# Will this change to a Trainium2 kernel pass its check?

The kernel runs 3 model parts in a row (tinyllama, hgrn, minicpm2) on the 8 cores of one Trainium2 chip. It is written with Tile and Bass and kept as a source tree under src/, which a build step joins into one file. The check builds it, runs it in the instruction-level simulator with the race detector on, and compares the outputs with a reference. The source before the change passes.

## The change

~~~diff
--- a/src/common/stream.py
+++ b/src/common/stream.py
@@ -1,6 +1,6 @@
 from concourse import mybir
 from src.common.ctx import BF16
-RING = 3
+RING = 6
 class Load:
     def __init__(self, name, first, last, pieces, aside=False):
         self.name, self.first, self.last, self.pieces, self.aside = name, first, last, pieces, aside
--- a/src/hgrn/plan.py
+++ b/src/hgrn/plan.py
@@ -10,9 +10,9 @@
     ("z", 256, "gatesA", "mix", 6), ("z_fullA", 2048, "upA", "proj2"), ("z_halfA", 2304, "upA", "proj2"),
     ("z_fullB", 2048, "upA", "proj2"), ("z_halfB", 2304, "upA", "proj2"), ("z_fullT", 384, "upA", "tail"), ("z_halfT", 448, "upA", "tail"),
     ("z_fullD", 1664, "upA", "mix"), ("z_halfD", 1888, "upA", "mix"),
-    ("xn2", 1024, "proj2", "up3", 4), ("xg2", 512, "proj2", "mix", 4), ("xg2_allA", 4096, "upA", "tail"), ("xg2_allB", 4096, "upA", "scores"),
+    ("xn2", 1024, "gatesA", "up3", 4), ("xg2", 512, "gatesA", "mix", 4), ("xg2_allA", 4096, "upA", "tail"), ("xg2_allB", 4096, "upA", "scores"),
     ("xg2_allT", 768, "upA", "tail"), ("xg2_allD", 3328, "qkv3", "proj3"),
-    ("row4", 512, "proj2", "proj3", 4), ("hid2", 1024, "proj2", "up3", 4),
+    ("row4", 512, "gatesB", "proj3", 4), ("hid2", 1024, "gatesB", "up3", 4),
     ("part2", 4096, "tail", "up3", 3), ("part2T", 768, "tail", "up3"),
     ("recv2A", 4096, "upA", "up3"), ("recv2T", 768, "upA", "qkv3"), ("recv2B", 4096, "qkv3", "up3"), ("recv2D", 3328, "qkv3", "up3"),
     ("y1", 1536, "proj2", "fin3"), ("landing", 4096, "qkv3", "fin3"), ("x3", 100, "proj2", "up3"), ("x3_all", 832, "upA", "qkv3"),
@@ -29,7 +29,7 @@
     Load("wg2", "proj", "gatesB", by_ktiles(KT, 640, 2, lambda ins: [(0, ins["hgrn_w_f"]), (256, ins["hgrn_w_u"]), (448, ins["hgrn_w_y"])])),
     Load("wp2", "proj", "mix", rows_192("hgrn_w_o_own")),
     Load("wgu2", "downB", "proj3", _gate_up),
-    Load("wd2", "gatesB", "up3", by_ktiles(4, 1536, 1, lambda ins: [(0, ins["hgrn_w_mdown"])])),
+    Load("wd2", "downB", "up3", by_ktiles(4, 1536, 1, lambda ins: [(0, ins["hgrn_w_mdown"])])),
 ]
 def join_ends(cx):
     for t in cx.stream.arrived["wg2"]:
--- a/src/minicpm2/plan.py
+++ b/src/minicpm2/plan.py
@@ -27,7 +27,7 @@
     return [(t[:], ins["minicpm2_w_down"].rearrange("(k p) n -> p k n", p=120))]
 LOADS = [
     Load("k_past", "downB", "proj2", _past("minicpm2_k_past")),
-    Load("wq3", "gatesB", "qkv3", by_ktiles(KT, 320, 4, lambda ins: [(at, ins["minicpm2_w_" + x]) for at, x in ((0, "q"), (192, "k"), (256, "v"))])),
+    Load("wq3", "tail", "qkv3", by_ktiles(KT, 320, 4, lambda ins: [(at, ins["minicpm2_w_" + x]) for at, x in ((0, "q"), (192, "k"), (256, "v"))])),
     Load("v_past", "tail", "mix", _past("minicpm2_v_past")),
     Load("wp3", "tail", "proj3", rows_192("minicpm2_w_o_own")),
     Load("wgu3", "qkv3", "up3", by_ktiles(KT, 960, 1, lambda ins: [(0, ins["minicpm2_w_gate"]), (480, ins["minicpm2_w_up"])])),
--- a/src/schedule.py
+++ b/src/schedule.py
@@ -14,10 +14,10 @@
 GROUPS = (
     ("mixA", "mixB", "xg1A", "xg1 sums A", "mixC", "xg1B", "xg1 sums B", "xg1C", "xg1 sums C"),
     (
-        "part1A", "y0gA", "y0g sums A", "part1B", "part1C", "y0gB", "y0g sums B", "zA", "y0gC", "y0g sums C", "zB", "zT",
-        "xg2A", "xg2 sums A", "xg2T", "xg2 sums T", "xg2B", "xg2 sums B", "zD", "part2T", "part2A", "x3",
+        "part1A", "y0gA", "y0g sums A", "part1B", "part1C", "y0gB", "y0g sums B", "zA", "y0gC", "y0g sums C", "xg2A",
+        "xg2 sums A", "zB", "zT", "xg2T", "xg2 sums T", "xg2B", "xg2 sums B", "zD", "part2T", "part2A", "x3",
     ),
-    ("y0", "xg2D", "xg2 sums D", "m", "part2B", "x4", "part2D", "y1AB", "y2", "y1C"),
+    ("xg2D", "xg2 sums D", "m", "y0", "x4", "part2B", "part2D", "y2", "y1AB", "y1C"),
 )
 UP, DOWN = (6, 0, 1, 2), (3, 4, 5)
 ORDERED = {getattr(mybir.EngineType, e) for e in ("PE", "Activation", "DVE", "Pool", "SP")}
@@ -35,15 +35,17 @@
         with tc.manual_schedule(engines=ORDERED):
             start(cx)
             tinyllama(cx)
-            minicpm2(cx, *hgrn(cx))
+            minicpm2(cx, hgrn(cx))
             cx.exchange.finish()
 def start(cx):
     consts.warm(cx)
     consts.identity(cx, "ident", BF16)
     consts.identity(cx, "ident32", F32)
     inputs.load(cx)
-    cx.stream.feed("vec_rows", "wo1", "x_own", "own_rows", "bias_o")
-    cx.stream.feed("wgu1", count=5)
+    cx.stream.feed("vec_rows", "wo1")
+    cx.stream.feed("wgu1", count=4)
+    cx.stream.feed("x_own", "own_rows", "bias_o")
+    cx.stream.feed("wgu1", count=3)
     cx.exchange = Exchange(cx, [[(name, EXCHANGES[name]) for name in group] for group in GROUPS])
 def tinyllama(cx):
     consts.build(cx)
@@ -55,7 +57,7 @@
     gates.prepare(cx)
     a, b, c = (project1.run(cx, chunk, n) for n, chunk in enumerate(ALL))
     cx.stream.hold(some(a, 1))
-    cx.stream.feed("wgu1", count=3)
+    cx.stream.feed("wgu1", count=2)
     go(a, woven)
     some(b, 3)
     up, scale = mlp1.up_by_rows(cx, A, (3, 4, 5)), mlp1.row(cx, A)
@@ -64,26 +66,26 @@
     go(b)
     some(up, 6)
     some(scale, 1)
-    some(c, 3)
+    some(up, 3)
     go(scale)
+    scale = mlp1.row(cx, B)
     some(up, 2)
-    go(c)
-    scale = mlp1.row(cx, B)
-    some(up, 3)
     some(scale, 1)
     some(up, 2)
     go(scale, up)
     up, scale = mlp1.up(cx, B, UP), mlp1.row(cx, C)
     some(up, 1)
+    some(c, 3)
+    some(up, 1)
+    go(c, up)
     some(scale, 1)
-    some(up, 1)
-    go(scale, up, mlp1.down(cx, A, DOWN))
+    go(mlp1.down(cx, A, DOWN), scale)
     up, summed = mlp1.up(cx, C, UP), finish1.reduce(cx, A, 3)
     some(up, 2)
     cx.stream.hold(some(up, 1))
     go(summed)
 def hgrn(cx):
-    cx.stream.feed("k_past", "wgu2")
+    cx.stream.feed("k_past", "wgu2", "wd2")
     p2.join_ends(cx)
     go(mlp1.down(cx, B, DOWN), mlp1.down(cx, C, DOWN))
     gated, summed, turning = gates.run(cx, A, (6, 0, 1, 2, 4)), finish1.reduce(cx, B, 5), cache.turn(cx, (3, 5))
@@ -92,56 +94,46 @@
     go(gated, summed)
     some(turning, 2)
     go(scan.run(cx, A, [A]), finish1.reduce(cx, C, 3))
-    some(turning, 8)
-    gated = gates.run(cx, B, (6, 0, 1, 2, 4))
-    cx.stream.hold(some(gated, 1))
-    cx.stream.feed("wd2", "wq3")
-    go(gated)
-    a, b = project2.run(cx, A, A, 3), project2.run(cx, B, B, 4)
-    gated = gates.run(cx, C, (5, 6, 0, 1, 2))
-    some(a, 1)
-    some(gated, 1)
-    go(scan.run(cx, B, [B]), gated)
-    sent = scan.run(cx, C, [TAIL, BODY])
+    some(turning, 5)
+    a = project2.run(cx, A, A, 3)
+    some(a, 2)
+    go(gates.run(cx, B, (6, 0, 1, 2, 4)), a, scan.run(cx, B, [B]), gates.run(cx, C, (5, 6, 0, 1, 2)))
+    up, sent = mlp2.up(cx, A, (3, 4), early=1), scan.run(cx, C, [TAIL, BODY])
+    some(up, 1)
     some(sent, 1)
-    go(a)
+    scale = mlp2.row(cx, A)
+    some(scale, 1)
     qkv3.prepare(cx)
-    go(turning)
-    some(b, 1)
-    go(project2.run(cx, TAIL, C, 6), b, sent)
-    scale, up = mlp2.row(cx, A), mlp2.up(cx, A, (0, 1), early=1)
+    go(turning, scale, project2.run(cx, TAIL, C, 6), project2.run(cx, B, B, 5), up, sent)
+    few, down, scale = mlp2.few(cx, TAIL, (0, 1)), mlp2.down(cx, A, (2, 3, 4)), mlp2.row(cx, B)
+    cx.stream.hold(some(few, 1))
+    cx.stream.feed("wq3", "v_past", "wp3")
+    go(few, down)
     some(scale, 1)
+    go(finish2.reduce(cx, TAIL, TAIL, 5), scale)
+    up = mlp2.up(cx, B, (0, 1))
     some(up, 1)
-    go(scale, up)
-    few, down = mlp2.few(cx, TAIL, (2, 3)), mlp2.down(cx, A, (4, 5, 6))
-    cx.stream.hold(some(few, 1))
-    cx.stream.feed("v_past", "wp3")
-    go(few, down, finish2.reduce(cx, TAIL, TAIL, 2))
-    scale, up, stored = mlp2.row(cx, B, False), mlp2.up(cx, B, (0, 1)), finish1.store(cx, 5)
-    go(scale)
-    some(up, 1)
-    some(stored, 1)
-    return up, stored
-def minicpm2(cx, b, stored):
+    return up
+def minicpm2(cx, b):
     asking, scored, mixed = qkv3.run(cx), scores.run(cx), mix.run(cx)
     cx.stream.hold(some(asking, 1))
     cx.stream.feed("wgu3")
     go(project2.run(cx, BODY, C, 6), asking)
     some(scored, 1)
     cx.stream.feed("wd3")
-    go(b, scored, mixed, stored)
-    scale, d = mlp2.row(cx, BODY, False), mlp2.up(cx, BODY, (4, 5))
-    go(mlp2.down(cx, B, (4, 5, 6)), finish2.reduce(cx, A, A, 1), scale)
-    some(d, 1)
-    go(project3.run(cx), d, mlp2.down(cx, BODY, (4, 5, 6)), finish2.reduce(cx, B, B, 2))
-    raised, stored = mlp3.up(cx), finish2.store(cx, (A, B), 3)
+    go(b, scored, mixed)
+    scale, d, stored = mlp2.row(cx, BODY), mlp2.up(cx, BODY, (4, 5)), finish1.store(cx, 3)
+    go(scale, d)
+    some(stored, 1)
+    go(project3.run(cx), mlp2.down(cx, B, (4, 5, 6)), mlp2.down(cx, BODY, (4, 5, 6)), stored)
+    raised = mlp3.up(cx)
     some(raised, 12)
-    some(stored, 1)
-    go(raised, mlp3.down(cx))
+    go(finish2.reduce(cx, A, A, 1), raised, finish2.reduce(cx, B, B, 2), mlp3.down(cx))
     last = finish3.run(cx)
     some(last, 1)
-    go(finish2.reduce(cx, BODY, BODY, 3), stored)
-    stored = finish2.store(cx, (C,), 2)
-    some(stored, 1)
-    go(last, stored)
+    ab, d = finish2.store(cx, (A, B), 3), finish2.store(cx, (C,), 4)
+    some(ab, 1)
+    go(finish2.reduce(cx, BODY, BODY, 2))
+    some(d, 1)
+    go(last, ab, d)
 
--- a/src/tinyllama/plan.py
+++ b/src/tinyllama/plan.py
@@ -7,7 +7,7 @@
     ("gain32", 64, "in", "attn"), ("wide", 1536, "in", "attn"), ("table", 1536, "in", "attn"), ("wkv", 4096, "in", "attn"),
     ("raw", 768, "in", "attn", 2), ("both", 1536, "in", "attn", 2), ("turned", 2304, "in", "attn"), ("v", 1152, "in", "attn"),
     ("p", 1536, "in", "attn", 4), ("pT", 1536, "in", "attn", 4),
-    ("mixT", 512, "in", "upB", 3), ("mix_all", 4096, "in", "proj", 3),
+    ("mixT", 512, "in", "upB", 3), ("mix_all", 4096, "in", "upB", 3),
     ("xn1", 1024, "proj", "gatesA", 3), ("xg1", 512, "proj", "gatesA", 3),
     ("xg1_allA", 4096, "in", "upA"), ("xg1_allB", 4096, "in", "upB"), ("xg1_allC", 4096, "in", "upC"),
     ("row2", 512, "upA", "upC", 3), ("hid1A", 1536, "upA", "downA"), ("hid1B", 1536, "upB", "downB"), ("hid1C", 1536, "upC", "downB"),
@@ -41,11 +41,11 @@
 LOADS = [
     Load("gain1", "in", "attn", [([128, KT], _gain)]),
     Load("angles", "in", "attn", [([128, 2, TT, 32], _angles)]),
-    Load("x_own", "in", "proj", [([128, TT, 256], _own)]),
+    Load("x_own", "in", "upB", [([128, TT, 256], _own)]),
     Load("x1", "in", "attn", [([128, 2048], _x_piece(tile)) for tile in range(TT)]),
     Load("raw_kv", "in", "attn", [([128, 2, KT, 64], _kv_piece)]),
     Load("wq", "in", "attn", [([128, 4, 256], _p_major("tinyllama_w_q", 4)(k)) for k in range(0, KT, 4)]),
-    Load("wo1", "in", "proj", by_ktiles(KT, 256, 4, lambda ins: [(0, ins["tinyllama_w_o"])])),
+    Load("wo1", "in", "upB", by_ktiles(KT, 256, 4, lambda ins: [(0, ins["tinyllama_w_o"])])),
     Load("wgu1", "in", "upC", by_ktiles(KT, 2 * HIDDEN + 64, 1, lambda ins: [(0, ins["tinyllama_w_gate"]), (HIDDEN + 64, ins["tinyllama_w_up"])])),
     Load("wd1", "proj", "downB", _down + [([128, 1, 2048], _down_last, _pad)]),
 ]
~~~

## Review

The diff changes the ring length, tile lifetimes, load phases, exchange groups and the order of the generators. What is the present order of generators and feeds in src/schedule.py, which the diff rewrites?

~~~text
$ cat -n src/schedule.py | sed -n '1,80p'
1	from concourse import bass, mybir
2	from src.common import arena, consts, matmul, vectors
3	from src.common.chunks import A, ALL, B, BODY, C, TAIL
4	from src.common.ctx import BF16, F32, Ctx
5	from src.common.exchange import Exchange
6	from src.common.stream import Stream
7	from src.common.weave import run as go, some
8	from src.tinyllama import plan as p1, inputs, qkv as qkv1, attention, project as project1, mlp as mlp1, finish as finish1
9	from src.hgrn import plan as p2, gates, scan, project as project2, mlp as mlp2, finish as finish2
10	from src.minicpm2 import plan as p3, cache, qkv as qkv3, scores, mix, project as project3, mlp as mlp3, finish as finish3
11	LOADS = vectors.LOADS + p1.LOADS + p2.LOADS + p3.LOADS
12	BUFFERS = consts.BUFFERS + p1.BUFFERS + p2.BUFFERS + p3.BUFFERS + [b for load in LOADS for b in load.buffers()]
13	EXCHANGES = p1.EXCHANGES | p2.EXCHANGES | p3.EXCHANGES
14	GROUPS = (
15	    ("mixA", "mixB", "xg1A", "xg1 sums A", "mixC", "xg1B", "xg1 sums B", "xg1C", "xg1 sums C"),
16	    (
17	        "part1A", "y0gA", "y0g sums A", "part1B", "part1C", "y0gB", "y0g sums B", "zA", "y0gC", "y0g sums C", "zB", "zT",
18	        "xg2A", "xg2 sums A", "xg2T", "xg2 sums T", "xg2B", "xg2 sums B", "zD", "part2T", "part2A", "x3",
19	    ),
20	    ("y0", "xg2D", "xg2 sums D", "m", "part2B", "x4", "part2D", "y1AB", "y2", "y1C"),
21	)
22	UP, DOWN = (6, 0, 1, 2), (3, 4, 5)
23	ORDERED = {getattr(mybir.EngineType, e) for e in ("PE", "Activation", "DVE", "Pool", "SP")}
24	def run(tc, ins, outs):
25	    places = arena.solve(BUFFERS)
26	    with tc.tile_pool(name="arena", bufs=1) as sbuf, tc.psum_pool(name="banks", bufs=1) as psum:
27	        cx = Ctx(tc, dict(ins), outs, sbuf, psum, places)
28	        owned = bass.ds((cx.pid % 6) * 256, 256)
29	        for name in ("hgrn_w_o", "minicpm2_w_o"):
30	            cx.ins[name + "_own"] = cx.ins[name][:, owned]
31	        for name in vectors.OWNED:
32	            cx.ins[name + "_own"] = cx.ins[name][owned]
33	        cx.ins["tinyllama_x_own"] = cx.ins["tinyllama_x"][:, bass.ds(cx.pid * 256, 256)]
34	        cx.stream = Stream(cx, LOADS)
35	        with tc.manual_schedule(engines=ORDERED):
36	            start(cx)
37	            tinyllama(cx)
38	            minicpm2(cx, *hgrn(cx))
39	            cx.exchange.finish()
40	def start(cx):
41	    consts.warm(cx)
42	    consts.identity(cx, "ident", BF16)
43	    consts.identity(cx, "ident32", F32)
44	    inputs.load(cx)
45	    cx.stream.feed("vec_rows", "wo1", "x_own", "own_rows", "bias_o")
46	    cx.stream.feed("wgu1", count=5)
47	    cx.exchange = Exchange(cx, [[(name, EXCHANGES[name]) for name in group] for group in GROUPS])
48	def tinyllama(cx):
49	    consts.build(cx)
50	    qkv1.prepare(cx)
51	    matmul.keep_warm(cx, 7168, 4)
52	    woven = attention.run(cx)
53	    some(woven, 1)
54	    vectors.turn(cx)
55	    gates.prepare(cx)
56	    a, b, c = (project1.run(cx, chunk, n) for n, chunk in enumerate(ALL))
57	    cx.stream.hold(some(a, 1))
58	    cx.stream.feed("wgu1", count=3)
59	    go(a, woven)
60	    some(b, 3)
61	    up, scale = mlp1.up_by_rows(cx, A, (3, 4, 5)), mlp1.row(cx, A)
62	    cx.stream.hold(some(up, 1))
63	    cx.stream.feed("wgu1", "wd1", "wg2", "wp2")
64	    go(b)
65	    some(up, 6)
66	    some(scale, 1)
67	    some(c, 3)
68	    go(scale)
69	    some(up, 2)
70	    go(c)
71	    scale = mlp1.row(cx, B)
72	    some(up, 3)
73	    some(scale, 1)
74	    some(up, 2)
75	    go(scale, up)
76	    up, scale = mlp1.up(cx, B, UP), mlp1.row(cx, C)
77	    some(up, 1)
78	    some(scale, 1)
79	    some(up, 1)
80	    go(scale, up, mlp1.down(cx, A, DOWN))
~~~

How does src/common/exchange.py order the groups, and which semaphores and shared buffers does it use for them?

~~~text
$ cat -n src/common/exchange.py | sed -n '1,80p'
1	from concourse import mybir
2	from concourse.replica_groups import get_cc_xor_peer_info
3	from src.common.ctx import F32
4	GROUPS = [list(range(8))]
5	ARMS = 256
6	FROM_ALL = "recv3"
7	DRAM = "dram"
8	SLOTS = 64
9	LOOSE = 6
10	ROWS = "R p f -> S p R f"
11	class Exchange:
12	    def __init__(self, cx, groups):
13	        self.cx, self.groups, self.at, self.todo, self.unread = cx, groups, -1, [], {}
14	        self._open_next()
15	    def _open_next(self):
16	        self.at += 1
17	        if self.at == len(self.groups):
18	            return
19	        cx, group = self.cx, self.groups[self.at]
20	        self.todo = [name for name, _ in group]
21	        self._settle()
22	        landing = [self._landing(*tile) for _, tiles in group for tile in tiles]
23	        slots = SLOTS if self.at == 0 else 2 * len(group)
24	        self.opening = cx.tc.collective(replica_groups=GROUPS, shared_outs=landing, sems=slots, stream=f"group{self.at % 2}")
25	        self.cc = self.opening.__enter__()
26	        self.free = list(self.cc.sems)
27	    def _landing(self, buffer, chunk, shape, dtype):
28	        cx = self.cx
29	        if buffer != DRAM:
30	            tile = cx.tile(buffer, shape, dtype, chunk)
31	            if buffer == FROM_ALL:
32	                cx.nc.gpsimd.memset(tile[:], 0.0)
33	            return tile[:]
34	        cx.live[DRAM + chunk] = cx.nc.dram_tensor(f"landing_{chunk}", list(shape), dtype)
35	        return cx[DRAM + chunk][:, :, :]
36	    def _sent(self, name):
37	        assert self.todo.pop(0) == name, name
38	        if not self.todo:
39	            self.opening.__exit__(None, None, None)
40	            self._open_next()
41	    def _settle(self, loose=LOOSE):
42	        for key in list(self.unread)[: max(len(self.unread) - loose, 0)]:
43	            cc, slot, count, sources = self.unread.pop(key)
44	            cc.wait_inc(slot, count, acquire_for_writing=sources, block_collective=True)
45	    def finish(self):
46	        self._settle(0)
47	    def hold(self, instruction):
48	        cx = self.cx
49	        gate = cx.nc.gpsimd.memset(cx.tile("tiny", [1, 1], F32)[:], 0.0)
50	        how = mybir.DependencyInfo(mybir.DependencyClass.Sync, mybir.DependencyReason.DATA)
51	        cx.tc.add_manual_dep(gate.ins, instruction.ins.name, how, reason="one exchange after the other")
52	    def send(self, name, parts, form="repeat"):
53	        assert self.todo[0] == name, (self.todo, name)
54	        self._settle()
55	        cc, arrived, read = self.cc, self.free.pop(), self.free.pop()
56	        total = 0
57	        for dst, src, pattern in parts:
58	            total += cc.remote_dma_broadcast_einops(dst, src, remote_sem=arrived, local_sem=read, **{form: pattern})
59	        cc.wait_inc(arrived, total, acquire=[dst for dst, _, _ in parts])
60	        count = len(parts) * self.cx.nc.gpsimd.remote_dma_broadcast_local_sem_inc
61	        self.unread[name] = (cc, read, count, [src for _, src, _ in parts])
62	        self._sent(name)
63	    def send_192(self, name, full, half, sent_full, sent_half):
64	        self.send(name, [(full, sent_full, ROWS), (half[0:64, 1:9], sent_half, ROWS), (half[64:128, 0:8], sent_half, ROWS)])
65	    def send_words(self, name, dst, src):
66	        self.send(name, [(dst[:].bitcast(F32), src[:].bitcast(F32), ROWS)])
67	    def send_to_rank0(self, name, dst, slot, src):
68	        assert self.todo[0] == name, (self.todo, name)
69	        cx, cc, arrived = self.cx, self.cc, self.free.pop()
70	        for arm in cx.tc.SwitchCoreId([mybir.EngineType.Pool], n=ARMS):
71	            rank = arm.logical % 8
72	            peer = _route(arm, rank, 0)
73	            for to, what in zip(slot(rank), src):
74	                cc.remote_dma(to, what, remote_sem=arrived, pid=peer.peer_pid, routing_id=peer.peer_routing_id, dma_engine_mask=peer.peer_dma_mask)
75	            if rank == 0:
76	                engines = len(src) * sum(bin(_route(arm, r, 0).peer_dma_mask).count("1") for r in range(8))
77	                cc.wait_inc(arrived, engines, acquire=[dst])
78	        self._sent(name)
79	def _route(arm, sender, receiver):
80	    return get_cc_xor_peer_info(arm.logical - arm.logical % 8 + sender, sender ^ receiver, node_id_4=arm.node_id_4)
~~~

The send order assertion at exchange.py line 53 needs the senders in the hgrn MLP, unseen so far. What does src/hgrn/mlp.py send and allocate, and where does it yield?

~~~text
$ cat -n src/hgrn/mlp.py | sed -n '1,64p'
1	from src.common import glu, matmul, norm, pipeline
2	from src.common.ctx import ACT, ALU, BF16, F32
3	from src.hgrn.config import D, KT, OWNERS
4	def row(cx, whole, on_pool=True):
5	    return norm.gathered_row(cx, cx["sums_allxg2" + whole.name][:OWNERS], D, "row4", (7,), whole.name, on_pool)
6	def up(cx, part, ring, early=0):
7	    x, n = cx["xg2_all" + part.name], part.n
8	    hid = cx.tile("hid2", [128, 4, n], BF16, part.name)
9	    ktiles = [(k, x[:, k // 2, (k % 2) * n : (k % 2) * n + n]) for k in range(KT)]
10	    waiting = []
11	    for i in (0, 2):
12	        ps = cx.bank([128, 2, 2, n], F32, ring)
13	        for j in range(2):
14	            for side in range(2):
15	                at = side * 512 + (i + j) * 128
16	                last = matmul.accumulate(cx, [(ps[:, j, side], lambda k, at=at: cx.stream.ktile("wgu2", k)[:, at : at + 128])], ktiles)
17	        waiting.append((i, ps))
18	        if i >= 2 * early:
19	            for j, ps in waiting:
20	                glu.gated(cx, ps[:], cx["row4" + part.name][:], hid[:, j : j + 2, :])
21	            waiting = []
22	        yield last
23	def down(cx, part, ring):
24	    hid, n = cx["hid2" + part.name], part.n
25	    out = cx.tile("part2", [128, 8, 2, n], BF16, part.name)
26	    cx.nc.gpsimd.memset(out[:, OWNERS:], 0.0)
27	    def weights(s, m, k):
28	        at = s * 256 + m * 128
29	        return cx.stream.ktile("wd2", k)[:, at : at + 128]
30	    used = [hid, *cx.stream.arrived["wd2"]]
31	    pipeline.sums(cx, "down2", [128, 2, n], ring, OWNERS, [(k, hid[:, k, :]) for k in range(4)], weights, used, (out, lambda s: out[:, s]))
32	    yield
33	    _send(cx, part, out)
34	    yield
35	def _send(cx, part, out):
36	    recv = cx["recv2" + part.name]
37	    cx.exchange.send("part2" + part.name, [(recv[:], out[:].rearrange("p s m t -> p s (m t)"), "R p S f -> S p R f")], form="rearrange")
38	def few(cx, part, banks):
39	    nc, x, n, scale = cx.nc, cx["xg2_all" + part.name], part.n, row(cx, part)
40	    hid = cx.tile("hid2", [128, 4, n], BF16, part.name)
41	    ktiles = [(k, x[:, k // 2, (k % 2) * n : (k % 2) * n + n]) for k in range(KT)]
42	    ps = cx.bank([128, 2, 4, n], F32, (banks[0],))
43	    for tile in range(8):
44	        side, i = tile // 4, tile % 4
45	        if tile in (1, 7):
46	            next(scale)
47	        at = side * 512 + i * 128
48	        last = matmul.accumulate(cx, [(ps[:, side, i], lambda k: cx.stream.ktile("wgu2", k)[:, at : at + 128])], ktiles)
49	    by = cx["row4" + part.name][:].unsqueeze(1).to_broadcast([128, 8, n])
50	    pre, side = cx.tile("pre", [128, 2, 4, n], F32), cx.tile("side", [128, 4, n], BF16)
51	    nc.vector.tensor_tensor(out=pre[:].rearrange("p s i t -> p (s i) t"), in0=ps[:].rearrange("p s i t -> p (s i) t"), in1=by, op=ALU.mult)
52	    nc.scalar.activation(out=side[:], in_=pre[:, 0], func=ACT.Silu)
53	    nc.vector.tensor_tensor(out=hid[:], in0=side[:], in1=pre[:, 1], op=ALU.mult)
54	    yield last
55	    out = cx.tile("part2", [128, 8, 2, n], BF16, part.name)
56	    nc.gpsimd.memset(out[:, OWNERS:], 0.0)
57	    ps = cx.bank([128, OWNERS, 2, n], F32, (banks[1],))
58	    for s in range(OWNERS):
59	        for m in range(2):
60	            at = s * 256 + m * 128
61	            matmul.accumulate(cx, [(ps[:, s, m], lambda k: cx.stream.ktile("wd2", k)[:, at : at + 128])], [(k, hid[:, k, :]) for k in range(4)])
62	    nc.vector.tensor_copy(out[:, :OWNERS], ps[:])
63	    _send(cx, part, out)
64	    yield
~~~

mlp.py lines 23 to 37 and line 63 show the part2 sends. How does src/common/weave.py interleave generators, which decides the engine order and the send order?

~~~text
$ cat -n src/common/weave.py | sed -n '1,9p'
1	def run(*stages):
2	    for stage in stages:
3	        for _ in stage:
4	            pass
5	def some(stage, units):
6	    out = None
7	    for _ in range(units):
8	        out = next(stage, None)
9	    return out
~~~

The send order needs the hgrn project code, and the file text is still unseen. What does src/hgrn/project.py allocate, send and yield, and in which steps?

~~~text
$ cat -n src/hgrn/project.py | sed -n '1,20p'
1	from src.common import matmul, residual
2	from src.common.chunks import within
3	from src.common.ctx import F32
4	from src.tinyllama.project import kept
5	def run(cx, chunk, whole, bank):
6	    nc, n = cx.nc, chunk.n
7	    y = cx["y0" + whole.name][:, :, within(chunk, whole)]
8	    ps = cx.bank([128, 2, n], F32, (bank,))
9	    nc.tensor.matmul(ps[:], lhsT=cx["ident"][:], rhs=y, start=True, stop=False)
10	    for m in range(2):
11	        nc.tensor.matmul(ps[:, m], lhsT=cx.stream.arrived["bias_o"][0][:, m * 128 : m * 128 + 128], rhs=cx["ones_row"][:, :n], start=False, stop=False)
12	    targets = [(ps[:, m], lambda k, m=m: cx.stream.ktile("wp2", k)[:, m * 128 : m * 128 + 128]) for m in range(2)]
13	    last = matmul.accumulate(cx, targets, ktiles(cx["z_full" + chunk.name], cx["z_half" + chunk.name]), first=False)
14	    yield last
15	    residual.gather(cx, chunk, kept(cx, chunk, ps, "hgrn_g_m", "xg2", "xn2"), "xg2")
16	    yield
17	    residual.send_sums(cx, chunk, "xg2")
18	    yield
19	def ktiles(full, half):
20	    return [(k, full[:, k, :]) for k in range(8)] + [(8 + j, half[:, 2 * j + 1, :]) for j in range(4)]
~~~

weave.py runs each generator to its end in argument order; new schedule leaves the first product of mlp2.up A in bank 3 ungated (mlp.py lines 11 to 22) before the remaining turning on banks 3 and 5. Does src/minicpm2/cache.py still take bank 3 then?

~~~text
$ cat -n src/minicpm2/cache.py | sed -n '1,14p'
1	from src.common import transpose
2	from src.common.ctx import BF16
3	from src.minicpm2.config import BLOCKS, PAIRS
4	from src.minicpm2.plan import past
5	def turn(cx, ring):
6	    nc = cx.nc
7	    kT = cx.tile("kT3", [128, PAIRS, 642], BF16)
8	    for j in range(PAIRS):
9	        ps = cx.bank([128, BLOCKS * 128], BF16, ring)
10	        for two in range(2):
11	            blocks = [(k * 128, past(cx, "k_past", 2 * j + two, k)) for k in range(BLOCKS)]
12	            transpose.to_bank(cx, ps, blocks, at=two * 64)
13	        (nc.scalar.copy if j % 2 else nc.vector.tensor_copy)(kT[:, j, 0:640], ps[:])
14	        yield
~~~

The outcome of that overlap depends on how a bank is allocated. What do lines 11 to 28 of src/common/ctx.py pass to the pool, and does a new tile release the one before?

~~~text
$ cat -n src/common/ctx.py | sed -n '1,28p'
1	from concourse import mybir
2	BF16, F32, I32 = mybir.dt.bfloat16, mybir.dt.float32, mybir.dt.int32
3	ALU, ACT = mybir.AluOpType, mybir.ActivationFunctionType
4	BANK = 2048
5	class Ctx:
6	    def __init__(self, tc, ins, outs, sbuf, psum, places):
7	        self.tc, self.nc, self.ins, self.outs = tc, tc.nc, ins, outs
8	        self.sbuf, self.psum, self.places = sbuf, psum, places
9	        self.live, self.turns = {}, {}
10	        self.pid = self.nc.sync.partition_id()
11	    def tile(self, name, shape, dtype, chunk=""):
12	        place = name + chunk if name + chunk in self.places else name
13	        offset, step, slots = self.places[place]
14	        turn = self.turns.get(place, 0)
15	        self.turns[place] = turn + 1
16	        size = 2 if dtype == BF16 else 4
17	        for n in shape[1:]:
18	            size *= n
19	        assert size <= step, f"{name}: {size} bytes in a buffer of {step}"
20	        t = self.sbuf.tile(list(shape), dtype, offset=offset + (turn % slots) * step, name=f"{name}{turn}")
21	        self.live[name + chunk] = t
22	        return t
23	    def __getitem__(self, name):
24	        return self.live[name]
25	    def bank(self, shape, dtype, ring):
26	        turn = self.turns.get(ring, 0)
27	        self.turns[ring] = turn + 1
28	        return self.psum.tile(list(shape), dtype, offset=ring[turn % len(ring)] * BANK, name=f"bank{ring[turn % len(ring)]}")
~~~

cache.py line 9 takes banks 3 and 5 in turn per pair, and ctx.py line 28 places a bank at a fixed offset. The number of pairs decides whether turn 8 in bank 3 follows the ungated product. What are PAIRS, BLOCKS, OWNERS, KT and the banks of the users of cx.bank in src/minicpm2?

~~~text
$ grep -rnE 'PAIRS =|PAIRS,|BLOCKS|HEADS|OWNERS|KT =|KT,|bank\(|TILES|D =|D, ' src/minicpm2
src/minicpm2/mix.py:3:from src.minicpm2.config import BLOCKS, ROWS, SEQS
src/minicpm2/mix.py:7:    ps = cx.bank([128, BLOCKS, ROWS], BF16, (0,))
src/minicpm2/mix.py:8:    for k in range(BLOCKS):
src/minicpm2/mix.py:9:        transpose.to_bank(cx, ps[:, k, :], [(0, p[:, k * 128 : k * 128 + 128])])
src/minicpm2/mix.py:12:    new = cx.bank([SEQS, ROWS], BF16, (1,))
src/minicpm2/mix.py:13:    transpose.to_bank(cx, new, [(0, spread[:])])
src/minicpm2/mix.py:14:    pT, p_new = cx.tile("pT3", [128, BLOCKS, ROWS], BF16), cx["p_new"]
src/minicpm2/mix.py:18:    out = cx.bank([128, 6, 64], F32, (6,))
src/minicpm2/mix.py:21:        for k in range(BLOCKS + 1):
src/minicpm2/mix.py:24:                weights, values = (pT[:, k], past(cx, "v_past", b, k)) if k < BLOCKS else (p_new, new_v[:])
src/minicpm2/mix.py:25:                nc.tensor.matmul(out[32 * i : 32 * i + 3, q, :], lhsT=weights[:, 3 * b : 3 * b + 3], rhs=values, start=k == 0, stop=k == BLOCKS)
src/minicpm2/mix.py:32:    ps = cx.bank([64, 6, 128], BF16, (0,))
src/minicpm2/mix.py:34:        transpose.to_bank(cx, ps[:, q, :], [(0, m4[:, q, :])])
src/minicpm2/config.py:2:D, SEQS, PAST, HEAD, GROUP = 1536, 24, 640, 64, 3
src/minicpm2/config.py:4:KT, OWNERS, PAIRS, BLOCKS = 12, 6, 12, 5
src/minicpm2/mlp.py:3:from src.minicpm2.config import DEPTH, HIDDEN, KT, SEQS
src/minicpm2/mlp.py:8:    gate, lift = (cx.bank([SEQS, HIDDEN], F32, (n,)) for n in (4, 5))
src/minicpm2/mlp.py:16:    ps = cx.bank([120, 4, SEQS], BF16, (6,))
src/minicpm2/mlp.py:18:        transpose.to_bank(cx, ps[:, k, :], [(0, hid[:, k * 120 : k * 120 + 120])])
src/minicpm2/mlp.py:23:    ps = cx.bank([128, 384], F32, (0,))
src/minicpm2/project.py:8:    banks = [cx.bank([128, SEQS], F32, (1 + m,)) for m in range(2)]
src/minicpm2/plan.py:4:from src.minicpm2.config import BLOCKS, KT, PAIRS, SEQS
src/minicpm2/plan.py:21:            return [(t[:], ins[name].rearrange("b h (p k) e -> p (b h) (k e)", k=BLOCKS)[:, b : b + STEP])]
src/minicpm2/plan.py:22:        return [128, STEP, BLOCKS * 64], fill
src/minicpm2/plan.py:30:    Load("wq3", "gatesB", "qkv3", by_ktiles(KT, 320, 4, lambda ins: [(at, ins["minicpm2_w_" + x]) for at, x in ((0, "q"), (192, "k"), (256, "v"))])),
src/minicpm2/plan.py:33:    Load("wgu3", "qkv3", "up3", by_ktiles(KT, 960, 1, lambda ins: [(0, ins["minicpm2_w_gate"]), (480, ins["minicpm2_w_up"])])),
src/minicpm2/finish.py:2:from src.minicpm2.config import KT, SEQS
src/minicpm2/finish.py:9:    ps = cx.bank([128, 384], F32, (1,))
src/minicpm2/cache.py:3:from src.minicpm2.config import BLOCKS, PAIRS
src/minicpm2/cache.py:7:    kT = cx.tile("kT3", [128, PAIRS, 642], BF16)
src/minicpm2/cache.py:9:        ps = cx.bank([128, BLOCKS * 128], BF16, ring)
src/minicpm2/cache.py:11:            blocks = [(k * 128, past(cx, "k_past", 2 * j + two, k)) for k in range(BLOCKS)]
src/minicpm2/cache.py:12:            transpose.to_bank(cx, ps, blocks, at=two * 64)
src/minicpm2/scores.py:3:from src.minicpm2.config import PAIRS, ROWS
src/minicpm2/scores.py:6:    ps = cx.bank([ROWS, 1024], F32, (2,))
src/minicpm2/qkv.py:3:from src.minicpm2.config import D, GROUP, KT, OWNERS, ROWS, SEQS
src/minicpm2/qkv.py:17:    h = cx.tile(name, [128, OWNERS, 2, SEQS], BF16)
src/minicpm2/qkv.py:19:    g = cx["vec"][:, at : at + KT].rearrange("p (c m) -> p c m", m=2).unsqueeze(3).to_broadcast([128, OWNERS, 2, SEQS])
src/minicpm2/qkv.py:20:    x = gathered[:, :OWNERS, 0:48].rearrange("p c (m t) -> p c m t", m=2)
src/minicpm2/qkv.py:22:    sums = norm.total(cx, gathered[0:SEQS, :OWNERS, 48:50].bitcast(F32))
(43 lines in all)
~~~

minicpm2/config.py line 4 gives 12 pairs, so 2 + 5 turned pairs leave pairs 7 to 11 after the first product of mlp2.up A. That a tile placed over a live one must wait is so far an assumption from ctx.py line 28. Which docs pages say what an allocation at a taken offset waits for?

~~~text
$ grep -rnE 'offset=|same (offset|slot|address|bytes)|release|[Dd]eadlock|stale|use.after|last (use|access|read)' docs
(library or docs, not printed)
~~~

The docs grep pointed to docs/trainium-docs/programming-models/02-tile.md lines 48 to 62, which say Tile waits on overlapping tiles and that some overlaps stop the compile. Does a first write at a taken offset wait for readers of the old tile that come later in program order?

~~~text
$ cat -n docs/trainium-docs/programming-models/02-tile.md | sed -n '44,92p'
(library or docs, not printed)
~~~

02-tile.md line 48 says a first write waits for the last use of the tile beneath it. Does glu.py read the product of mlp2.up on an engine that also copies in cache.turn?

~~~text
$ grep -rnE 'nc\.|cx\.nc' src/common/glu.py
3:    nc, (rows, n) = cx.nc, ps.shape
5:    nc.vector.tensor_tensor(out=pre[:rows], in0=ps, in1=scale, op=ALU.mult)
6:    nc.scalar.activation(out=out, in_=pre[:rows], func=ACT.Silu)
8:    nc, (_, m, _, n) = cx.nc, ps.shape
11:    nc.vector.tensor_tensor(out=pre[:].rearrange("p m s t -> p (m s) t"), in0=ps.rearrange("p m s t -> p (m s) t"), in1=by, op=ALU.mult)
12:    nc.scalar.activation(out=side[:], in_=pre[:, :, 0], func=ACT.Silu)
13:    nc.vector.tensor_tensor(out=out, in0=side[:], in1=pre[:, :, 1], op=ALU.mult)
15:    nc, n = cx.nc, ps.shape[1]
17:    nc.vector.tensor_tensor(out=pre[:], in0=ps[0:64], in1=scale[0:64], op=ALU.mult)
18:    nc.scalar.activation(out=side[:], in_=pre[:], func=ACT.Silu)
19:    nc.vector.tensor_tensor(out=lift[:], in0=ps[64:128], in1=scale[64:128], op=ALU.mult)
20:    nc.vector.tensor_tensor(out=out, in0=side[:], in1=lift[:], op=ALU.mult)
~~~

glu.py line 11 reads the product on vector, as cache.py line 13 copies even pairs. The docs settled the wait at a taken offset; whether the engines keep program order is open. What do the docs say of tc.manual_schedule, which schedule.py line 35 opens for PE and DVE among others?

~~~text
$ grep -rnE manual_schedule docs/trainium-docs/programming-models
(library or docs, not printed)
~~~

02-tile.md line 184 says listed engines issue in the written order. Does the check stop at the cycle between bank 3's first product and the later turning? The SBUF placement, the weights ring, and the exchange steps that were not read stay open.

## Verdict

1. The change makes mlp2.up A use banks (3, 4) with early=1 and takes its first step before turning ends.
2. mlp.py lines 12 to 21: the first product, in bank 3, stays ungated at the first yield; glu.gated reads it in the second step.
3. Before: up A used banks (0, 1), after go(turning), so the turning banks (3, 5) were free of it.
4. Now: turning has done 2 + 5 = 7 of 12 pairs (minicpm2/config.py line 4), so go(turning) still does pairs 7 to 11. By cache.py line 9 pair 8 takes bank 3.
5. ctx.py line 28 places the bank by offset; 02-tile.md line 48 makes the first write wait for the last use of the older tile, glu.gated (glu.py line 11, vector).
6. schedule.py line 35 keeps written order (02-tile.md line 184). The vector copy of pair 8 (cache.py line 13) is written before that glu.gated and needs the PE transpose, which waits for glu.gated: a cycle. The second product of up also stands behind the transpose on PE.
7. Exchange order (exchange.py line 53): the senders read, in mlp.py and project.py, match group 1 in the new order; the other senders, those of minicpm2 among them, were not read, so group 2 is open.
8. Open: whether arena.solve finds room for the longer ranges, and ring semaphores with RING = 6. Neither removes the cycle. The cycle weighs most.

Forecast: deadlock.

## The check

~~~text
tile_stack_tinyllama_hgrn_minicpm2.py: 42 modules, 1564 lines
E   concourse.bass_interp.DeadlockException: Deadlock detected!
E   Tile bank3_2991 (needed by I-2992, InstMatmult from src/common/transpose.py:6) is waiting for a slot of tag 'offset=6144 bytes=2048 bufs=1 align_bytes=32' of pool 'banks' (bufs=1); all of that tag's slots are held by bank3_2894.
E   If the tiles on a line above must be live at the same time, raise bufs= for their tag or give some of them another tag.
E   If tiles on the same bytes must be live at the same time, give one of them other bytes, for example with offset= or a larger ring window.
Core 0 deadlocked waiting for tile slot bank3_2991 (space=PSUM, bytes=262144, tag=Some("offset=6144 bytes=2048 bufs=1 align_bytes=32_banks_98")) in I-2992
(cores stuck: [0]; every core's waits and its program are in check.log)
1 failed
~~~

## Finding the cause

The output answers that the build stops with a deadlock: bank3_2991, needed by a transpose at transpose.py line 6, waits for a slot held by bank3_2894. What does check.log say of bank3_2894?

~~~text
$ grep -rnE 'bank3_2894|bank3_2991' check.log
17778:Core 0 deadlocked waiting for tile slot bank3_2991 (space=PSUM, bytes=262144, tag=Some("offset=6144 bytes=2048 bufs=1 align_bytes=32_banks_98")) in instruction I-2992
24172:E   Tile bank3_2991 (needed by I-2992, InstMatmult from src/common/transpose.py:6) is waiting for a slot of tag 'offset=6144 bytes=2048 bufs=1 align_bytes=32' of pool 'banks' (bufs=1); all of that tag's slots are held by bank3_2894.
~~~

The output names bank 3 by its tiles, bank3_2991 and bank3_2894, and by offset 6144, which is bank 3 at 2048 bytes each. Does qkv3.prepare, which stands between the first step of up A and turning, take a bank that a swapped ring would reach?

~~~text
$ cat -n src/minicpm2/qkv.py | sed -n '1,57p'
1	from src.common import norm, transpose, vectors
2	from src.common.ctx import ALU, BF16, F32
3	from src.minicpm2.config import D, GROUP, KT, OWNERS, ROWS, SEQS
4	def prepare(cx):
5	    nc = cx.nc
6	    a = cx.tile("angles3", [SEQS, 2, 32], BF16)
7	    for i, name in enumerate(("minicpm2_cos", "minicpm2_sin")):
8	        nc.scalar.dma_start(out=a[:, i, :], in_=cx.ins[name][0].partition_broadcast(SEQS))
9	    nc.gpsimd.memset(cx.tile("qz", [128, 940], BF16)[:], 0.0)
10	    for name, n in (("x3", 50), ("x4", 50), ("new_v", 64), ("p_new", ROWS)):
11	        nc.gpsimd.memset(cx.tile(name, [128, n], BF16)[:], 0.0)
12	    own = cx.tile("own3", [ROWS, SEQS], BF16)
13	    nc.gpsimd.memset(own[:], 1.0)
14	    for base, step in ((0, 1), (GROUP - 1, -1)):
15	        nc.gpsimd.affine_select(out=own[:], in_=own[:], compare_op=ALU.is_ge, fill=0.0, base=base, pattern=[[-GROUP * step, SEQS]], channel_multiplier=step)
16	def gained(cx, gathered, gain, name):
17	    h = cx.tile(name, [128, OWNERS, 2, SEQS], BF16)
18	    at = vectors.ROWS[gain]
19	    g = cx["vec"][:, at : at + KT].rearrange("p (c m) -> p c m", m=2).unsqueeze(3).to_broadcast([128, OWNERS, 2, SEQS])
20	    x = gathered[:, :OWNERS, 0:48].rearrange("p c (m t) -> p c m t", m=2)
21	    cx.nc.vector.tensor_tensor(out=h[:], in0=x, in1=g, op=ALU.mult)
22	    sums = norm.total(cx, gathered[0:SEQS, :OWNERS, 48:50].bitcast(F32))
23	    return h, norm.scale_columns(cx, sums[:], D)
24	def run(cx):
25	    nc = cx.nc
26	    h, scale = gained(cx, cx["x3_all"], "minicpm2_g_a", "h3")
27	    ps = cx.bank([SEQS, 320], F32, (0,))
28	    for k in range(KT):
29	        last = nc.tensor.matmul(ps[:], lhsT=h[:, k // 2, k % 2, :], rhs=cx.stream.ktile("wq3", k), start=k == 0, stop=k == KT - 1)
30	    flat = cx.tile("flat3", [SEQS, 5, 2, 32], F32)
31	    nc.vector.tensor_scalar(out=flat[:], in0=ps[:].rearrange("t (h s e) -> t h s e", s=2, e=32), scalar1=scale[:], scalar2=None, op0=ALU.mult)
32	    nc.gpsimd.tensor_copy(cx["new_v"][:SEQS], flat[:, 4].rearrange("t s e -> t (s e)"))
33	    turned = _rotate(cx, flat)
34	    yield last
35	    _place(cx, turned)
36	def _rotate(cx, flat):
37	    nc, a = cx.nc, cx["angles3"]
38	    cos, sin = (a[:, i, :].unsqueeze(1).to_broadcast([SEQS, 8, 32]) for i in range(2))
39	    out = cx.tile("turned3", [SEQS, 4, 2, 32], BF16)
40	    heads = flat[:, 0:4].rearrange("t h s e -> t (h s) e")
41	    straight, crossed = cx.tile("rot3", [SEQS, 4, 2, 32], F32), cx.tile("rot3", [SEQS, 4, 2, 32], F32)
42	    nc.vector.tensor_tensor(out=straight[:].rearrange("t h s e -> t (h s) e"), in0=heads, in1=cos, op=ALU.mult)
43	    nc.vector.tensor_tensor(out=crossed[:].rearrange("t h s e -> t (h s) e"), in0=heads, in1=sin, op=ALU.mult)
44	    nc.vector.tensor_tensor(out=out[:, :, 0], in0=straight[:, :, 0], in1=crossed[:, :, 1], op=ALU.subtract)
45	    nc.vector.tensor_tensor(out=out[:, :, 1], in0=straight[:, :, 1], in1=crossed[:, :, 0], op=ALU.add)
46	    return out
47	def _place(cx, turned):
48	    nc, kT, qz = cx.nc, cx["kT3"], cx["qz"]
49	    ps = cx.bank([64, 4, SEQS], BF16, (1,))
50	    for n in range(4):
51	        transpose.to_bank(cx, ps[:, n, :], [(0, turned[:, n].rearrange("t s e -> t (s e)"))])
52	    for two in range(2):
53	        rows = slice(two * 64, two * 64 + 64)
54	        to = qz[rows, two * 3 : two * 3 + 936].rearrange("p (j r) -> p j r", r=78)[:, :, 0:3]
55	        src = ps[:, 0:3, two::2].rearrange("p g j -> p j g")
56	        nc.vector.tensor_scalar(out=to, in0=src, scalar1=0.125, scalar2=None, op0=ALU.mult)
57	        nc.vector.tensor_copy(kT[rows, :, 640], ps[:, 3, two::2])
~~~

The output does not print the changed schedule text. How do the lines on mlp2.up and turning now read in src/schedule.py, and at which numbers?

~~~text
$ grep -rnE 'mlp2\.|turning|project2' src/schedule.py
9:from src.hgrn import plan as p2, gates, scan, project as project2, mlp as mlp2, finish as finish2
91:    gated, summed, turning = gates.run(cx, A, (6, 0, 1, 2, 4)), finish1.reduce(cx, B, 5), cache.turn(cx, (3, 5))
95:    some(turning, 2)
97:    some(turning, 5)
98:    a = project2.run(cx, A, A, 3)
101:    up, sent = mlp2.up(cx, A, (3, 4), early=1), scan.run(cx, C, [TAIL, BODY])
104:    scale = mlp2.row(cx, A)
107:    go(turning, scale, project2.run(cx, TAIL, C, 6), project2.run(cx, B, B, 5), up, sent)
108:    few, down, scale = mlp2.few(cx, TAIL, (0, 1)), mlp2.down(cx, A, (2, 3, 4)), mlp2.row(cx, B)
114:    up = mlp2.up(cx, B, (0, 1))
121:    go(project2.run(cx, BODY, C, 6), asking)
125:    scale, d, stored = mlp2.row(cx, BODY), mlp2.up(cx, BODY, (4, 5)), finish1.store(cx, 3)
128:    go(project3.run(cx), mlp2.down(cx, B, (4, 5, 6)), mlp2.down(cx, BODY, (4, 5, 6)), stored)
~~~

The output shows a transpose waiting for the slot that bank3_2894 holds, qkv3.prepare takes no bank, and schedule.py line 101 holds the ring. Which tile does bank3_2894 belong to by the instructions around I-2895 that the log prints?

~~~text
$ grep -rnE 'bank(3|4|5)_[0-9]+.*(row4|wgu2|k_past)|I-2895:|I-2989:' check.log
(not printed)
~~~

Which instructions that write or read banks does the log print?

~~~text
$ grep -rnE 'bank4_[0-9]+|xg2_allA.*bank|E  ' check.log
20006:I-1585:  PE Matmult no_sync_deps=[I-1582] out=[sym_ap(bank4_1567)] in=[sym_ap(hid10_906), sym_ap(wd1.00_965)] start_tensor_calc=True stop_tensor_calc=False tile_size=(128, 128) tile_position=(0, 0)  layer=timed_kernel
20007:I-1586:  PE Matmult no_sync_deps=[I-1585] out=[sym_ap(bank4_1567)] in=[sym_ap(hid10_906), sym_ap(wd1.10_970)] start_tensor_calc=False stop_tensor_calc=False tile_size=(128, 128) tile_position=(0, 0)  layer=timed_kernel
20008:I-1587:  PE Matmult no_sync_deps=[I-1586] out=[sym_ap(bank4_1567)] in=[sym_ap(hid10_906), sym_ap(wd1.20_975)] start_tensor_calc=False stop_tensor_calc=False tile_size=(128, 128) tile_position=(0, 0)  layer=timed_kernel
20009:I-1588:  PE Matmult no_sync_deps=[I-1587] out=[sym_ap(bank4_1567)] in=[sym_ap(hid10_906), sym_ap(wd1.30_980)] start_tensor_calc=False stop_tensor_calc=False tile_size=(128, 128) tile_position=(0, 0)  layer=timed_kernel
20010:I-1589:  PE Matmult no_sync_deps=[I-1588] out=[sym_ap(bank4_1567)] in=[sym_ap(hid10_906), sym_ap(wd1.40_985)] start_tensor_calc=False stop_tensor_calc=False tile_size=(128, 128) tile_position=(0, 0)  layer=timed_kernel
20011:I-1590:  PE Matmult no_sync_deps=[I-1589] out=[sym_ap(bank4_1567)] in=[sym_ap(hid10_906), sym_ap(wd1.50_990)] start_tensor_calc=False stop_tensor_calc=True tile_size=(128, 128) tile_position=(0, 0)  layer=timed_kernel
20012:I-1591:  PE Matmult no_sync_deps=[I-1590] out=[sym_ap(bank4_1567)] in=[sym_ap(hid10_906), sym_ap(wd1.00_965)] start_tensor_calc=True stop_tensor_calc=False tile_size=(128, 128) tile_position=(0, 0)  layer=timed_kernel
20013:I-1592:  PE Matmult no_sync_deps=[I-1591] out=[sym_ap(bank4_1567)] in=[sym_ap(hid10_906), sym_ap(wd1.10_970)] start_tensor_calc=False stop_tensor_calc=False tile_size=(128, 128) tile_position=(0, 0)  layer=timed_kernel
20014:I-1593:  PE Matmult no_sync_deps=[I-1592] out=[sym_ap(bank4_1567)] in=[sym_ap(hid10_906), sym_ap(wd1.20_975)] start_tensor_calc=False stop_tensor_calc=False tile_size=(128, 128) tile_position=(0, 0)  layer=timed_kernel
20015:I-1594:  PE Matmult no_sync_deps=[I-1593] out=[sym_ap(bank4_1567)] in=[sym_ap(hid10_906), sym_ap(wd1.30_980)] start_tensor_calc=False stop_tensor_calc=False tile_size=(128, 128) tile_position=(0, 0)  layer=timed_kernel
20016:I-1595:  PE Matmult no_sync_deps=[I-1594] out=[sym_ap(bank4_1567)] in=[sym_ap(hid10_906), sym_ap(wd1.40_985)] start_tensor_calc=False stop_tensor_calc=False tile_size=(128, 128) tile_position=(0, 0)  layer=timed_kernel
20017:I-1596:  PE Matmult no_sync_deps=[I-1595] out=[sym_ap(bank4_1567)] in=[sym_ap(hid10_906), sym_ap(wd1.50_990)] start_tensor_calc=False stop_tensor_calc=True tile_size=(128, 128) tile_position=(0, 0)  update:S[down1_filled]++1 layer=timed_kernel
20019:I-1598: ACT TensorCopy no_sync_deps=[I-1597] out=[sym_ap(part10_1565)] in=[sym_ap(bank4_1567)]  update:S[down1_by_ACT]++1 layer=timed_kernel
[cut]
~~~

The log lines printed did not name what bank3_2894 holds; I-2992 reads k_past.5, copy 0. How many sequences does a piece of k_past hold, so that the pair of that transpose can be counted from past() in src/minicpm2/plan.py?

~~~text
$ grep -rnE 'STEP|def past|return cx' src/minicpm2
src/minicpm2/plan.py:17:STEP = 3
src/minicpm2/plan.py:21:            return [(t[:], ins[name].rearrange("b h (p k) e -> p (b h) (k e)", k=BLOCKS)[:, b : b + STEP])]
src/minicpm2/plan.py:22:        return [128, STEP, BLOCKS * 64], fill
src/minicpm2/plan.py:23:    return [piece(b) for b in range(0, SEQS, STEP)]
src/minicpm2/plan.py:24:def past(cx, name, b, k):
src/minicpm2/plan.py:25:    return cx.stream.arrived[name][b // STEP][:, b % STEP, k * 64 : k * 64 + 64]
~~~

STEP is 3 (plan.py line 17), and what bank3_2894 holds is still not printed. Do the log lines for the tile's nearby instruction numbers name wgu2 and xg2_allA as the operands of the product written before I-2992?

~~~text
$ grep -rnE 'I-29[0-9][0-9]: ' check.log
(not printed)
~~~

The log showed I-2992 alone in that range, not what bank3_2894 holds. plan.py lines 17 and 25 put sequence 16 into piece 16 // 3 = 5, so k_past.5 in bank 3 is pair 8, as computed. Does starting mlp2.up A in bank 4, with bank 3 second, let the build order turning and glu.gated?

The message says the transpose I-2992 (transpose.py line 6) needs bank3_2991 while bank3_2894 holds bank 3 (offset 6144 = 3 x 2048). I-2992 reads k_past.5, and pair 8 of cache.turn reads sequences 16 and 17 from that piece (16 // 3 = 5). The holder is likely the first product of mlp2.up A. The change, schedule.py line 101, gives up A the ring (3, 4) with early=1 and takes its first step before go(turning, ...) on line 107, where pairs 7 to 11 remain on banks 3 and 5. The product is read by glu.gated in the second step, written after pair 8's copy on vector and after its transpose on PE. Each engine keeps the written order, and the transpose waits for a reader behind it. Ring (4, 3) puts the waiting product in bank 4, and bank 3 is used after turning.

~~~diff
--- a/src/schedule.py
+++ b/src/schedule.py
@@ -98,7 +98,7 @@
     a = project2.run(cx, A, A, 3)
     some(a, 2)
     go(gates.run(cx, B, (6, 0, 1, 2, 4)), a, scan.run(cx, B, [B]), gates.run(cx, C, (5, 6, 0, 1, 2)))
-    up, sent = mlp2.up(cx, A, (3, 4), early=1), scan.run(cx, C, [TAIL, BODY])
+    up, sent = mlp2.up(cx, A, (4, 3), early=1), scan.run(cx, C, [TAIL, BODY])
     some(up, 1)
     some(sent, 1)
     scale = mlp2.row(cx, A)
~~~

The build likely orders all the instructions, since turning takes banks 3 and 5, TAIL and B take 6 and 5, and bank 4 stays with the waiting product. The simulator run then likely passes; the parts that were not read, such as the exchanges of minicpm2, could still fail.

~~~text
tile_stack_tinyllama_hgrn_minicpm2.py: 42 modules, 1564 lines
E   concourse.bass_interp.DeadlockException: Deadlock detected!
E   Tile p30_3803 (needed by I-3807, InstActivation from src/common/softmax.py:14) is waiting for a slot of tag 'offset=172448 bytes=1312 bufs=1 align_bytes=32' of pool 'arena' (bufs=1); live tiles on the bytes of that tag's free slots: y00_1900, y01_2368, y02_2507.
E   If tiles on the same bytes must be live at the same time, give one of them other bytes, for example with offset= or a larger ring window.
Core 0 deadlocked waiting for tile slot p30_3803 (space=SB, bytes=167936, tag=Some("offset=172448 bytes=1312 bufs=1 align_bytes=32_arena_95")) in I-3807
(cores stuck: [0]; every core's waits and its program are in check.log)
1 failed
~~~

The bank cycle is gone from the output; now softmax.py line 14 needs p3 at offset 172448, where y0 A, B and C still live. Which stages do plan lines over src/ give y0, p3 and y_own?

~~~text
$ grep -rnE '"(y0|y0A|p3|y_own|landing|pT3|sums)"|y_own|"y0' src
src/minicpm2/mix.py:6:    nc, p, new_v = cx.nc, cx["p3"], cx["new_v"]
src/minicpm2/mix.py:14:    pT, p_new = cx.tile("pT3", [128, BLOCKS, ROWS], BF16), cx["p_new"]
src/minicpm2/plan.py:10:    ("p3", 1284, "scores", "mix"), ("pT3", 720, "mix", "mix"), ("p_new", 144, "proj2", "mix"),
src/minicpm2/scores.py:10:    p = cx.tile("p3", [ROWS, 642], BF16)
src/schedule.py:17:        "part1A", "y0gA", "y0g sums A", "part1B", "part1C", "y0gB", "y0g sums B", "zA", "y0gC", "y0g sums C", "xg2A",
src/schedule.py:20:    ("xg2D", "xg2 sums D", "m", "y0", "x4", "part2B", "part2D", "y2", "y1AB", "y1C"),
src/common/consts.py:16:    ("sums", 512, "proj", "proj3", 4),
src/common/consts.py:22:    ("y_own", 1536, "proj2", LAST, 2),
src/common/residual.py:25:    sums = cx.tile("sums", [1, n], F32)
src/common/residual.py:30:    own = cx.tile("y_own", [128, groups, 256], BF16)
src/common/residual.py:43:        every = cx["landing" + name]
src/tinyllama/plan.py:15:    ("y0", 512, "upC", "qkv3", 3), ("y0g", 512, "upC", "tail", 3),
src/tinyllama/plan.py:16:    ("y0g_allA", 4096, "upA", "gatesA"), ("y0g_allB", 4096, "upA", "gatesB"), ("y0g_allC", 4096, "upA", "gatesB"),
src/tinyllama/plan.py:62:        "y0g": [("y0g_all", c.name, every, BF16)],
src/tinyllama/plan.py:63:        "y0g sums ": [("sums_all", "y0g" + c.name, [8, c.n], F32)],
src/tinyllama/plan.py:66:EXCHANGES["y0"] = [("dram", "y0", [8, 128, 768], BF16)]
src/tinyllama/finish.py:6:    y = cx.tile("y0", [128, 2, n], BF16, chunk.name)
src/tinyllama/finish.py:8:    residual.gather(cx, chunk, residual.with_gain(cx, chunk, y[:], "hgrn_g_a", "y0g"), "y0g")
src/tinyllama/finish.py:9:    sq = cx.tile("sq", [128, 2, n], BF16, "y0g" + chunk.name)
src/tinyllama/finish.py:12:    residual.send_sums(cx, chunk, "y0g")
src/tinyllama/finish.py:15:    yield from residual.store(cx, "y0", [cx["y0" + chunk.name] for chunk in ALL], cx.outs[0], 8, (bank,))
src/hgrn/gates.py:4:COLUMNS = {"f0": 0, "u0": 256, "f1u1": 128, "y0": 448, "y1": 512}
src/hgrn/gates.py:9:    x, n = cx["y0g_all" + chunk.name], chunk.n
src/hgrn/gates.py:25:    glu.silu_scaled(cx, ps["y0"][:], row[:], sides[0][:])
src/hgrn/project.py:7:    y = cx["y0" + whole.name][:, :, within(chunk, whole)]
src/hgrn/plan.py:18:    ("y1", 1536, "proj2", "fin3"), ("landing", 4096, "qkv3", "fin3"), ("x3", 100, "proj2", "up3"), ("x3_all", 832, "upA", "qkv3"),
src/hgrn/plan.py:46:EXCHANGES["y1C"] = [("landing", "y1C", [128, 8, 256], BF16)]
~~~

tinyllama/plan.py line 15 gives y0 the stages upC to qkv3. How does the changed src/schedule.py order mix, the y0 store of finish1 and project3, that is, in which stage is y0 read last?

~~~text
$ cat -n src/schedule.py | sed -n '104,140p'
104	    scale = mlp2.row(cx, A)
105	    some(scale, 1)
106	    qkv3.prepare(cx)
107	    go(turning, scale, project2.run(cx, TAIL, C, 6), project2.run(cx, B, B, 5), up, sent)
108	    few, down, scale = mlp2.few(cx, TAIL, (0, 1)), mlp2.down(cx, A, (2, 3, 4)), mlp2.row(cx, B)
109	    cx.stream.hold(some(few, 1))
110	    cx.stream.feed("wq3", "v_past", "wp3")
111	    go(few, down)
112	    some(scale, 1)
113	    go(finish2.reduce(cx, TAIL, TAIL, 5), scale)
114	    up = mlp2.up(cx, B, (0, 1))
115	    some(up, 1)
116	    return up
117	def minicpm2(cx, b):
118	    asking, scored, mixed = qkv3.run(cx), scores.run(cx), mix.run(cx)
119	    cx.stream.hold(some(asking, 1))
120	    cx.stream.feed("wgu3")
121	    go(project2.run(cx, BODY, C, 6), asking)
122	    some(scored, 1)
123	    cx.stream.feed("wd3")
124	    go(b, scored, mixed)
125	    scale, d, stored = mlp2.row(cx, BODY), mlp2.up(cx, BODY, (4, 5)), finish1.store(cx, 3)
126	    go(scale, d)
127	    some(stored, 1)
128	    go(project3.run(cx), mlp2.down(cx, B, (4, 5, 6)), mlp2.down(cx, BODY, (4, 5, 6)), stored)
129	    raised = mlp3.up(cx)
130	    some(raised, 12)
131	    go(finish2.reduce(cx, A, A, 1), raised, finish2.reduce(cx, B, B, 2), mlp3.down(cx))
132	    last = finish3.run(cx)
133	    some(last, 1)
134	    ab, d = finish2.store(cx, (A, B), 3), finish2.store(cx, (C,), 4)
135	    some(ab, 1)
136	    go(finish2.reduce(cx, BODY, BODY, 2))
137	    some(d, 1)
138	    go(last, ab, d)
~~~

y0 is placed up to qkv3 (tinyllama/plan.py line 15), p3 from scores to mix, and the first step of the store now stands at schedule.py line 127, after mixed and before project3. Which buffers and loads begin in stages mix, proj3 or later, so that the last stage for y0 can be chosen?

~~~text
$ grep -rnE '"(scores|mix|proj3|up3)", ("|LAST)' src
src/minicpm2/plan.py:9:    ("qz", 1880, "proj2", "scores"), ("own3", 48, "proj2", "mix"), ("spread3", 48, "mix", "mix"),
src/minicpm2/plan.py:10:    ("p3", 1284, "scores", "mix"), ("pT3", 720, "mix", "mix"), ("p_new", 144, "proj2", "mix"),
src/minicpm2/plan.py:11:    ("m4", 768, "mix", "mix"), ("mA", 48, "mix", "fin3"), ("mB", 48, "mix", "fin3"),
src/minicpm2/plan.py:13:    ("xn3", 192, "proj3", "proj3"), ("sq3", 96, "proj3", "proj3"), ("x4", 100, "proj2", "fin3"), ("x4_all", 832, "qkv3", "fin3"),
src/minicpm2/plan.py:14:    ("h4", KT * 24 * 2, "up3", "up3"), ("side3", 960, "up3", "up3"), ("hid3", 960, "up3", "up3"), ("hidT3", 192, "up3", "up3"),
src/minicpm2/plan.py:15:    ("part3", 768, "up3", "fin3"), ("y2", 768, "fin3", "fin3"), ("recv3", 6144, "qkv3", "fin3"),
src/minicpm2/plan.py:34:    Load("wd3", "scores", "up3", [([120, 4, 1536], _down)]),
src/common/timeline.py:10:    "qkv3", "scores", "mix", "proj3",
src/common/timeline.py:11:    "up3", "fin3",
~~~

The grep showed xn3 and sq3 beginning at proj3, and h4, side3, hid3, hidT3, part3 and y2 later, beside p3, pT3, spread3, m4, mA, mB and wd3 from scores or mix. Does the arena still find room, and the build an order, with y0 held up to mix?

The message says p3 (offset 172448, softmax.py line 14) waits for bytes on which all three y0 tiles are live. tinyllama/plan.py line 15 gives y0 the range upC to qkv3, and minicpm2/plan.py line 10 gives p3 scores to mix, so arena.solve may lay one on the other. The old schedule made finish1.store before qkv3.run, where it read y0 on PE in its first step. The change moves the store to schedule.py lines 125 and 127, after scored and mixed on line 124. The write of p3 stands before the y0 transposes of the store but must wait for them, and PE meets the mix work that needs p3 before those transposes: a cycle. The range of y0 was not extended with the move. The store's first step ends before project3.run, so mix is the last stage needed.

~~~diff
--- a/src/tinyllama/plan.py
+++ b/src/tinyllama/plan.py
@@ -12,7 +12,7 @@
     ("xg1_allA", 4096, "in", "upA"), ("xg1_allB", 4096, "in", "upB"), ("xg1_allC", 4096, "in", "upC"),
     ("row2", 512, "upA", "upC", 3), ("hid1A", 1536, "upA", "downA"), ("hid1B", 1536, "upB", "downB"), ("hid1C", 1536, "upC", "downB"),
     ("part1", 4096, "downA", "gatesB", 3), ("recv1A", 4096, "upA", "upC"), ("recv1B", 4096, "upA", "gatesA"), ("recv1C", 4096, "upA", "gatesA"),
-    ("y0", 512, "upC", "qkv3", 3), ("y0g", 512, "upC", "tail", 3),
+    ("y0", 512, "upC", "mix", 3), ("y0g", 512, "upC", "tail", 3),
     ("y0g_allA", 4096, "upA", "gatesA"), ("y0g_allB", 4096, "upA", "gatesB"), ("y0g_allC", 4096, "upA", "gatesB"),
 ]
 def _p_major(name, chunk):
~~~

The arena likely still finds room with 1536 bytes held for two more stages, p3 gets other bytes, and the build likely orders the rest, after which the simulator run likely passes. A new layout could still bring out another range that is too short.

~~~text
tile_stack_tinyllama_hgrn_minicpm2.py: 42 modules, 1564 lines
Relative error of output 0 in the simulator: 5.338e-03
Relative error of output 1 in the simulator: 7.062e-03
Relative error of output 2 in the simulator: 7.231e-03
1 passed
~~~

The fix was run again with one part left out at a time (lines of the changed kernel):
- src/schedule.py:101: needed; without it: E   concourse.bass_interp.DeadlockException: Deadlock detected!
- src/tinyllama/plan.py:15: needed; without it: E   concourse.bass_interp.DeadlockException: Deadlock detected!

## Why

The change makes two cycles of waits. In src/schedule.py, mlp2.up A with ring (3, 4) leaves its first product to a glu.gated written after pair 8 of cache.turn, whose transpose needs bank 3. The printed lines do not say what bank3_2894 holds, but ring (4, 3) cleared that message. Then p3 waited for the bytes of three y0 tiles: finish1.store, which reads them, had moved behind mixed, while src/tinyllama/plan.py ended y0 at qkv3. With y0 held to mix the check passed; with either patch left out it deadlocked.

The verdict was right; the first try was needed but not enough, as the range of y0 still ended before its moved store.

In these runs the build failed where bank3_2991 and p3 were written on bytes whose older tile had a reader written later, and held where those readers came first or the bytes differed.

Read before the verdict: src/schedule.py:1-80, src/common/exchange.py:1-80, src/hgrn/mlp.py:1-64, src/common/weave.py:1-9, src/hgrn/project.py:1-20, src/minicpm2/cache.py:1-14, src/common/ctx.py:1-28, docs/trainium-docs/programming-models/02-tile.md:44-92.
